# Will this change to a Trainium2 kernel pass its check?

The kernel runs 4 model parts in a row (eva02, gmlpl, whispd, pythia410) on the 8 cores of one Trainium2 chip. It is written with Tile and Bass and kept as a source tree under src/, which a build step joins into one file. The check builds it, runs it in the instruction-level simulator with the race detector on, and compares the outputs with a reference. The source before the change passes.

## The change

~~~diff
--- a/src/eva02/ffn.py
+++ b/src/eva02/ffn.py
@@ -23,12 +23,15 @@
     s.keep(hid, a.pairs[pair], p.silu[i % 2])
     s.keep(st, w.hid, w.hst)
     return hid, st
+def normalize(env, s, w, mv_ready):
+    wait(env.nc.vector, mv_ready)
+    for i in range(w.n):
+        t = s.dve(env.nc.vector.tensor_scalar(out=w.hid[:, i, :], in0=w.hid[:, i, :], scalar1=w.mv[:, i, 0:1], scalar2=w.mv[:, i, 1:2], op0=Alu.subtract, op1=Alu.mult))
+    s.keep(t, w.mv)
+    return t
 def norm_hidden(env, s, p, k, w, mv_ready, banks, free=None):
     nc, a = env.nc, env.arena
-    wait(nc.vector, mv_ready)
-    for i in range(w.n):
-        t = s.dve(nc.vector.tensor_scalar(out=w.hid[:, i, :], in0=w.hid[:, i, :], scalar1=w.mv[:, i, 0:1], scalar2=w.mv[:, i, 1:2], op0=Alu.subtract, op1=Alu.mult))
-    s.keep(t, w.mv)
+    t = normalize(env, s, w, mv_ready)
     wait(nc.tensor, t, free)
     ready = []
     for j in range(c.FFK):
--- /dev/null
+++ b/src/eva02/pieces.py
@@ -0,0 +1,36 @@
+from concourse.mybir import ActivationFunctionType as Act
+from src.common.section import wait
+from src.common.warm import BANK
+from src.eva02 import config as c
+class Pieces:
+    def __init__(self, env, p, k, w):
+        self.env, self.nc, self.p, self.k, self.w = env, env.nc, p, k, w
+    def down(self, fill):
+        for j in range(c.FFK):
+            fill.add(lambda s, j=j: self.turn_hidden(s, j))
+        for i in range(self.w.n):
+            for h in range(2):
+                fill.add(lambda s, i=i, h=h: self.down_half(s, i, h))
+    def turn_hidden(self, s, j):
+        nc, p, w = self.nc, self.p, self.w
+        ps = self.env.arena.bank16(BANK, w.n * 128, c.FFW)
+        for i in range(w.n):
+            tr = nc.tensor.transpose(ps[:, i * 128:(i + 1) * 128], w.hid[:, i, j * c.FFW:(j + 1) * c.FFW], self.k.ident[:])
+        t = s.pe(tr)
+        wait(nc.scalar, t)
+        u = s.act(nc.scalar.activation(out=w.hidt[:, j, :], in_=ps, func=Act.Identity, scale=p.cols2("g_hid", j), bias=p.cols2("b_hid", j)))
+        s.keep(t, w.hid, self.k.ident)
+        s.keep(u, w.hidt, p.cols2.cols)
+        return u
+    def down_half(self, s, i, h):
+        nc, p, w, cols = self.nc, self.p, self.w, slice(h * 512, (h + 1) * 512)
+        ps = self.env.arena.bank(BANK)
+        for j in range(c.FFK):
+            mm = nc.tensor.matmul(ps, lhsT=w.hidt[:, j, i * 128:(i + 1) * 128], rhs=p.wdown[:, j, cols], start=j == 0, stop=j == c.FFK - 1)
+        t = s.pe(mm)
+        wait(nc.scalar, t)
+        u = s.act(nc.scalar.copy(w.part[:, i, cols], ps))
+        s.keep(t, w.hidt, p.wdown)
+        s.keep(u, w.part)
+        return u
+
--- a/src/eva02/steps.py
+++ b/src/eva02/steps.py
@@ -49,8 +49,9 @@
             free = cols.turn(env, k.ident, s)
             s.keep(free, cols.cols, env.arena.pairs[3])
 def pieces(env, n):
-    with Section(env, "pieces") as s:
-        env.fill.put(s, n)
+    if n:
+        with Section(env, "pieces") as s:
+            env.fill.put(s, n)
 def attend(env, pipe, rounds=None):
     with Section(env, "eva_attend") as s:
         pipe.use(s)
@@ -91,6 +92,12 @@
         used = {}
         for i in slots:
             used[i] = ffn.down_slot(env, s, p, w, i, i % 2, ready, used.get(i - 2))
+def norm_hidden(env, k, p, wave):
+    w = p.w[wave]
+    with Section(env, f"eva_norm_{wave}") as s:
+        done, mv = shared_stats.collect(env, s, k, w.st_all, w.mv, w.n, 6, c.EPS)
+        s.keep(done, env.arena.pairs[3])
+        s.keep(ffn.normalize(env, s, w, mv), w.hid)
 def finish(env, k, p, wave, pair, idle=0):
     with Section(env, f"eva_out_{wave}") as s:
         warm(env, s, k, idle)
--- /dev/null
+++ b/src/gmlpl/pieces.py
@@ -0,0 +1,39 @@
+from concourse.mybir import AluOpType as Alu
+from src.common.section import wait
+from src.common.warm import BANK
+from src.gmlpl import config as c
+class Pieces:
+    def __init__(self, env, p, k, w):
+        self.env, self.nc, self.p, self.k, self.w = env, env.nc, p, k, w
+    def output(self, fill):
+        for m in range(c.CK):
+            fill.add(lambda s, m=m: self.mix(s, m))
+        for i in range(self.w.n):
+            for h in range(2):
+                fill.add(lambda s, i=i, h=h: self.partial(s, i, h))
+    def mix(self, s, m):
+        nc, p, w = self.nc, self.p, self.w
+        t0, t1, last = w.tokens.start, w.tokens.stop, w.tiles[-1]
+        ps = self.env.arena.bank(BANK, t1 - t0)
+        nc.tensor.matmul(ps, lhsT=self.k.ones[:], rhs=p.bpos[:, t0:t1], start=True, stop=False)
+        for j in range(last + 1):
+            lo = max(t0, j * 128)
+            mm = nc.tensor.matmul(ps[:, lo - t0:], lhsT=p.v[j][:, m * 128:(m + 1) * 128], rhs=p.wt[:, j, lo:t1], start=False, stop=j == last)
+        t = s.pe(mm)
+        wait(nc.vector, t, s.bank7)
+        u = s.dve(nc.vector.tensor_tensor(out=w.u[:, m, :], in0=ps, in1=w.u[:, m, :], op=Alu.mult))
+        s.keep(t, *p.v[:last + 1], p.wt, p.bpos, self.k.ones)
+        s.keep(u, w.u)
+        return u
+    def partial(self, s, i, h):
+        nc, p, w, cols = self.nc, self.p, self.w, slice(h * 384, (h + 1) * 384)
+        ps = self.env.arena.bank(BANK, 384)
+        for m in range(c.CK):
+            mm = nc.tensor.matmul(ps, lhsT=w.u[:, m, i * 128:(i + 1) * 128], rhs=p.wout[:, m, cols], start=m == 0, stop=m == c.CK - 1)
+        t = s.pe(mm)
+        wait(nc.scalar, t)
+        u = s.act(nc.scalar.copy(w.part[:, i, cols], ps))
+        s.keep(t, w.u, p.wout)
+        s.keep(u, w.part)
+        return u
+
--- a/src/gmlpl/steps.py
+++ b/src/gmlpl/steps.py
@@ -32,6 +32,12 @@
 def project_main(env, k, p, wave):
     with Section(env, f"gmlp_main_{wave}") as s:
         s.keep(project.main_half(env, s, p, p.w[wave], (2, 3, 4)), *env.arena.pairs[1:3])
+def norm_gate(env, k, p, wave):
+    w = p.w[wave]
+    with Section(env, f"gmlp_norm_{wave}") as s:
+        done, mv = shared_stats.collect(env, s, k, w.st_all, w.mv, w.n, 6, c.EPS)
+        s.keep(done, env.arena.pairs[3])
+        spatial.norm_gate(env, s, p, w, mv)
 def mix(env, k, p, wave, idle=0):
     w, pairs = p.w[wave], env.arena.pairs
     with Section(env, f"gmlp_mix_{wave}") as s:
--- a/src/pythia410/attention.py
+++ b/src/pythia410/attention.py
@@ -38,7 +38,7 @@
     wait(nc.vector, e)
     wait(nc.vector, s.dve(nc.vector.reciprocal(p.sum[:], p.sum[:])))
     u = s.dve(nc.vector.tensor_scalar(out=p.p[:], in0=p.p[:], scalar1=p.sum[:], scalar2=None, op0=Alu.mult))
-    warm(env, s, k, 12)
+    env.fill.put(s, 2) or warm(env, s, k, 12)
     pt, pn = env.arena.bank16(banks[1], n), env.arena.bank16(banks[2], n, 1)
     wait(nc.tensor, u)
     t0 = s.pe(nc.tensor.transpose(pt, p.p[:, 0:c.PAST], k.ident[:n, :n]))
--- a/src/pythia410/project.py
+++ b/src/pythia410/project.py
@@ -54,7 +54,7 @@
         mm = nc.tensor.matmul(ps, lhsT=p.ha[:, kt, :], rhs=p.wqkv[:, kt].rearrange("p a n -> p (a n)"), start=False, stop=kt == c.KT - 1)
     t = s.pe(mm)
     s.keep(t, p.ha, p.wqkv, p.bqkv, k.ones)
-    warm(env, s, k, 8)
+    env.fill.put(s, 2) or warm(env, s, k, 8)
     heads = ps[:, 0:256].rearrange("p (h e) -> p h e", h=4)
     out = p.qkv[:, 0:2, :].rearrange("p a (h e) -> p (a h) e", h=2)
     lo, hi = heads[:, :, 0:n], heads[:, :, n:2 * n]
--- a/src/pythia410/steps.py
+++ b/src/pythia410/steps.py
@@ -11,7 +11,7 @@
         warm(env, s, k, idle)
         t = p.cols.turn(env, k.ident, s)
         u = project.enter(env, s, p, k, y, 0)
-        warm(env, s, k, 16)
+        env.fill.put(s, 3) or warm(env, s, k, 16)
         prime(env, s, k, Act.Gelu_apprx_tanh)
         ha, hm = project.activations(env, s, p, k, (4, 6), u, t)
         got = project.qkv(env, s, p, k, 2, ha)
--- a/src/schedule.py
+++ b/src/schedule.py
@@ -9,10 +9,12 @@
 from src.eva02 import load as eload
 from src.eva02 import steps as eva
 from src.eva02.attention import Pipeline
+from src.eva02.pieces import Pieces as EvaPieces
 from src.eva02.plan import Plan as EvaPlan
 from src.gmlpl import config as gc
 from src.gmlpl import load as gload
 from src.gmlpl import steps as gmlp
+from src.gmlpl.pieces import Pieces as GmlpPieces
 from src.gmlpl.plan import Plan as GmlpPlan
 from src.pythia410 import cache as pcache
 from src.pythia410 import config as pc
@@ -95,18 +97,18 @@
     with meet(env, "a", w.mg[:]) as m:
         whisp.self_attend(env, k, w)
         m.gather(w.mix[:], STATS)
-    eva.pieces(env, 6)
-    assert not env.fill.left
-    with meet(env, "b", eb.land[:]) as m:
-        eva.down(env, k, e, "b", [0])
-        wload.output_weights(env, w, stream, "co")
-        eva.down(env, k, e, "b", [1, 2])
-        m.scatter(eb.part[:], a=16)
+    eva.pieces(env, len(env.fill.left))
+    wload.output_weights(env, w, stream, "co")
+    eva.norm_hidden(env, k, e, "b")
+    EvaPieces(env, e, k, eb).down(env.fill)
     with meet(env, "a", w.pays[:], env.y1[0:2]) as m:
         whisp.cross_attend(env, k, w)
         m.scatter(w.pay[:], "R (S a) n -> S a R n", a=wc.OWN)
         gmlp.finish(env, k, g, "a", ea.out, 1)
         m.gather(ga.out[:], TO_DRAM, a=16)
+    with meet(env, "b", eb.land[:]) as m:
+        eva.pieces(env, len(env.fill.left))
+        m.scatter(eb.part[:], a=16)
     gmlp.store(env, ga)
     with meet(env, "a", w.xn[:]) as m:
         whisp.join(env, k, w, idle=6)
@@ -131,24 +133,25 @@
     gmlp.project_main(env, k, g, "b")
     pythia.turn_keys(env, k, q, CHUNKS[:3])
     pload.keys(env, q, stream, CHUNKS[3:])
-    with meet(env, "b", gb.land[:]) as m:
-        gmlp.mix(env, k, g, "b")
-        gmlp.partials(env, k, g, "b")
-        m.scatter(gb.part[:], a=16)
+    gmlp.norm_gate(env, k, g, "b")
     pload.weights(env, q, stream)
     pload.values(env, q, stream)
     pcache.tables(env, q)
     pythia.turn_keys(env, k, q, CHUNKS[3:])
+    GmlpPieces(env, g, k, gb).output(env.fill)
     with meet(env, "a", q.land[:, 0, :]) as m:
         pythia.tokens(env, k, q, w.y)
         m.scatter(q.part[:], whisp.TO_OWNERS, a=pc.OWN)
-    with meet(env, "b", env.y1[2:4]) as m:
-        gmlp.finish(env, k, g, "b", eb.out, 1)
-        m.gather(gb.out[:], TO_DRAM, a=16)
+    with meet(env, "b", gb.land[:]) as m:
+        eva.pieces(env, len(env.fill.left))
+        m.scatter(gb.part[:], a=16)
     whisp.store(env, w)
     with meet(env, "a", q.y[:]) as m:
         pythia.finish(env, k, q, idle=8)
         m.gather(q.yown[:], whisp.TO_ALL)
+    with meet(env, "b", env.y1[2:4]) as m:
+        gmlp.finish(env, k, g, "b", eb.out, 1)
+        m.gather(gb.out[:], TO_DRAM, a=16)
     gmlp.store(env, gb)
     pythia.store(env, q)
 def run(tc, ins, outs):
--- a/src/whispd/cross_attention.py
+++ b/src/whispd/cross_attention.py
@@ -34,7 +34,11 @@
         for i in range(c.ST):
             mm = nc.tensor.matmul(out[:, h, :], lhsT=p.cpt[h % 2][:, i, :], rhs=p.cv[:, i, h * 64:(h + 1) * 64], start=i == 0, stop=i == c.ST - 1)
         valued.append(s.pe(mm))
-    scores(0), scores(1), turn(0), scores(2), values(0), turn(1), values(1), turn(2), values(2)
+    scores(0), scores(1)
+    env.fill.put(s, 2)
+    turn(0), scores(2), values(0), turn(1)
+    env.fill.put(s, 1)
+    values(1), turn(2), values(2)
     wait(nc.vector, expd)
     r = s.dve(nc.vector.reciprocal(p.sum[:], stats[:, 3:6]))
     wait(nc.vector, r, valued[-1])
--- a/src/whispd/steps.py
+++ b/src/whispd/steps.py
@@ -31,13 +31,14 @@
         ps = a.pair(0, 384, c.T)
         ticks = back(env, s, k, ps, c.T, p.mixt, p.wo, p.brow[0], [(k.ident[:c.T, :c.T], p.xb)], u)
         s.keep(ticks[-1], p.mixt, p.wo, p.brow[0], p.xb, k.ones)
-        warm(env, s, k, 9)
         t, low = norm_sum(env, s, p.ln[1], ps, ticks, p.hi, p.lo, p.xn)
+        env.fill.put(s, 3) or warm(env, s, k, 9)
         ready = turn(env, s, p, k, p.xn, p.ht, (4, 6), "g_c", "b_c", t)
         s.keep(ready, p.xn)
         prime(env, s, k, Act.Exp)
         qs = heads_t(env, s, p, p.q, p.wcq, p.ht, (2, 3), "b_cq", 0.125, ready=ready)
         s.keep(s.now("pe"), p.wcq, p.ht)
+        env.fill.put(s, 1)
         cross_attention.attend(env, s, p, k, [qs, low])
 def join(env, k, p, idle=0):
     a = env.arena
~~~

## Review

The change moves the eva02 and gmlpl down projections of wave b into fill pieces that are put inside whispd and pythia410 sections, with any left over put by eva.pieces, and it reorders the exchanges. How do the first 80 lines of src/schedule.py order the sections, loads and exchanges before the change?

~~~text
$ cat -n src/schedule.py | sed -n '1,80p'
1	from concourse import mybir
2	from concourse.mybir import dt
3	from src.common.constants import Constants
4	from src.common.env import Env
5	from src.common.exchange import SPREAD, STATS, meet
6	from src.common.stream import Stream
7	from src.common.warm import Fill
8	from src.eva02 import config as ec
9	from src.eva02 import load as eload
10	from src.eva02 import steps as eva
11	from src.eva02.attention import Pipeline
12	from src.eva02.plan import Plan as EvaPlan
13	from src.gmlpl import config as gc
14	from src.gmlpl import load as gload
15	from src.gmlpl import steps as gmlp
16	from src.gmlpl.plan import Plan as GmlpPlan
17	from src.pythia410 import cache as pcache
18	from src.pythia410 import config as pc
19	from src.pythia410 import load as pload
20	from src.pythia410 import steps as pythia
21	from src.pythia410.plan import Plan as PythiaPlan
22	from src.whispd import config as wc
23	from src.whispd import enter as wenter
24	from src.whispd import load as wload
25	from src.whispd import steps as whisp
26	from src.whispd.plan import Plan as WhispPlan
27	from src.whispd.source import Source
28	ZONES = (("const", 1792), ("front", 43520), ("main", 22528), ("wave_a", 33856), ("wave_b", 44288), ("side", 58496), ("link", 8192))
29	ORDERED = {mybir.EngineType.PE, mybir.EngineType.Activation, mybir.EngineType.DVE, mybir.EngineType.Pool}
30	TO_DRAM = "R (b a) d -> S b (R a) d"
31	CHUNKS = list(range(pc.B // pc.CHUNK))
32	def program(env, k, stream, e, g, w, q):
33	    ea, eb, ga, gb = e.w["a"], e.w["b"], g.w["a"], g.w["b"]
34	    pa, pb = Pipeline(env, e, k, "a", 2), Pipeline(env, e, k, "b", 2)
35	    e.cols2.clear(env)
36	    w.cols.clear(env)
37	    eload.first(env, e, stream)
38	    wload.mask(env, w)
39	    eload.second(env, e, stream)
40	    wload.source(env, w, stream)
41	    eva.project(env, k, e)
42	    eva.columns(env, k, e.cols2, w.cols)
43	    Source(env, w, k, env.fill)
44	    eload.third(env, e, stream)
45	    with meet(env, "a", ea.land[:]) as m:
46	        eva.attend(env, pa)
47	        m.scatter(ea.part[:], a=16)
48	    k.select(env)
49	    with meet(env, "a", ea.rows[:]) as m:
50	        eva.attend(env, pb, 3)
51	        eva.own_rows(env, k, e, "a", pb)
52	        m.gather(ea.xn[:], SPREAD, a=16)
53	    with meet(env, "b", eb.land[:]) as m:
54	        eva.attend(env, pb)
55	        m.scatter(eb.part[:], a=16)
56	    with meet(env, "a", ea.st_all[:]) as m:
57	        eva.gate(env, k, e, "a", idle=4)
58	        m.gather(ea.st_rows[:], STATS)
59	    gload.weights(env, g, stream, after=ea.ht)
60	    with meet(env, "b", eb.rows[:]) as m:
61	        eva.own_rows(env, k, e, "b", 2)
62	        m.gather(eb.xn[:], SPREAD, a=16)
63	    with meet(env, "a", ea.land[:]) as m:
64	        eva.down(env, k, e, "a")
65	        m.scatter(ea.part[:], a=16)
66	    wload.attention_weights(env, w, stream, after=ea.mv)
67	    eva.gate(env, k, e, "b", [0])
68	    with meet(env, "a", ga.rows[:], env.y0[0:2]) as m:
69	        eva.finish(env, k, e, "a", 2, idle=6)
70	        gmlp.norm_rows(env, g, "a", ea.out)
71	        m.gather(ga.xn[:], SPREAD, a=16)
72	        m.gather(ea.out[:], TO_DRAM, a=16)
73	    eva.gate(env, k, e, "b", [1])
74	    gmlp.ahead(env, k, g)
75	    with meet(env, "a", ga.st_all[:]) as m:
76	        gmlp.project_in(env, k, g, "a", main=False, idle=6)
77	        m.gather(ga.st_rows[:], STATS)
78	    wload.ffn_weights(env, w, stream, after=ga.ht)
79	    wenter.residual_rows(env, w)
80	    eva.store(env, ea)
~~~

Which bank do the fill pieces use, and what does put return and consume in src/common/warm.py?

~~~text
$ cat -n src/common/warm.py | sed -n '1,80p'
1	from src.common.section import wait
2	BANK = 7
3	def warm(env, s, k, n):
4	    if not n:
5	        return None
6	    from_ident = k.ident[:].unsqueeze(1).to_broadcast([128, 4, 128])
7	    wait(env.nc.tensor, s.bank7)
8	    for _ in range(n):
9	        mm = env.nc.tensor.matmul(env.arena.bank(BANK), lhsT=k.ident[:], rhs=from_ident, start=True, stop=True)
10	    t = s.pe(mm)
11	    s.keep(t, k.ident, *env.arena.homes([BANK]))
12	    return t
13	def prime(env, s, k, func):
14	    s.keep(s.act(env.nc.scalar.activation(out=k.prime[:], in_=k.ones[:, :1], func=func)), k.prime, k.ones)
15	class Fill:
16	    def __init__(self, env):
17	        self.env, self.left = env, []
18	    def add(self, work):
19	        self.left.append(work)
20	    def put(self, s, n=1):
21	        found = bool(self.left)
22	        for _ in range(min(n, len(self.left))):
23	            wait(self.env.nc.tensor, s.bank7)
24	            t = self.left.pop(0)(s)
25	            s.bank7 = [s.bank7, t]
26	            s.keep(t, *self.env.arena.homes([BANK]))
27	        return found
~~~

warm.py lines 18 to 27 showed that put takes each piece behind a tensor-engine wait on s.bank7 and returns whether pieces stood in the list. The hazards so far are stale wdown bytes, bank 7 order and the exchanges. Where does src/eva02/plan.py place the tiles of the eva02 pieces?

~~~text
$ cat -n src/eva02/plan.py | sed -n '1,80p'
1	from src.common.arena import BF16, F32
2	from src.common.columns import Columns
3	from src.common.norm import NormBuffers, STATS
4	from src.eva02 import config as c
5	class Plan:
6	    def __init__(self, env, k):
7	        a, s = env.arena, env.src
8	        t = a["front"].take
9	        self.x = [t(f"e_x{i}", [128, c.D]) for i in range(c.SLOTS)]
10	        self.xn = [t(f"e_xn{i}", [128, c.D]) for i in range(c.SLOTS)]
11	        self.ht = t("e_ht", [128, c.KT, c.TOKENS])
12	        self.wk, self.wq, self.wv = (t(f"e_w{n}", [128, c.KT, c.COLS]) for n in "kqv")
13	        self.cs = t("e_cs", [128, 2, c.SLOTS, 32])
14	        self.csx = t("e_csx", [128, 2, c.SLOTS, 128])
15	        self.raw = t("e_rawk", [128, c.TOKENS])
16	        self.ln1 = [NormBuffers(a["front"], f"e_ln1_{i}", 128, c.D, k.power) for i in range(c.SLOTS)]
17	        a["front"].rewind()
18	        self.wgu = t("e_wgu", [128, c.KT, 2, c.FF])
19	        self.wdown = t("e_wdown", [c.FFW, c.FFK, c.D])
20	        t = a["main"].take
21	        self.brow = [None, t("e_brow1", [1, c.D])]
22	        self.bgu = t("e_bgu", [1, 2, c.FF])
23	        self.silu = [t(f"e_silu{i}", [128, c.FF]) for i in range(2)]
24	        vec = [(n, s("eva02_" + n), 128) for n in ("g_m", "b_m")] + [(n, s("eva02_" + n), c.FFW) for n in ("g_hid", "b_hid")]
25	        self.cols2 = Columns(env, a["main"], "e2", 6, vec)
26	        env.main_free = a["main"].at
27	        self.brow[0] = t("e_brow0", [1, c.D])
28	        self.cos = t("e_cos", [128, c.TOKENS])
29	        self.sin = t("e_sin", [128, c.TOKENS])
30	        self.rot = t("e_rot", [128, 128])
31	        self.turnsin = [t("e_turnsin0", [128, c.TOKENS]), t("e_turnsin1", [128, 384])]
32	        self.bq8 = t("e_bq8", [128, 1], F32)
33	        self.kk = t("e_kk", [128, c.TOKENS])
34	        self.v = t("e_v", [128, c.SLOTS, c.COLS])
35	        self.neg = [t(f"e_neg{i}", [128, 1], F32) for i in range(2)]
36	        self.sum = [t(f"e_sum{i}", [128, 1], F32) for i in range(2)]
37	        self.p = [t(f"e_p{i}", [128, c.TOKENS]) for i in range(2)]
38	        self.pt = [t(f"e_pt{i}", [128, c.TOKENS]) for i in range(2)]
39	        self.wo = t("e_wo", [128, c.D])
40	        self.w = {w: Wave(env, a["wave_" + w], k, w) for w in c.WAVES}
41	        self.cols = Columns(env, a["main"], "e", 2, [(n, s("eva02_" + n), 128) for n in ("g_a", "b_a", "b_q", "b_k", "b_v")])
42	class Wave:
43	    def __init__(self, env, zone, k, w):
44	        t, n, own = zone.take, len(c.WAVES[w]), c.own_rows(w)
45	        self.name, self.slots, self.own, self.n = w, c.WAVES[w], own, n
46	        self.land = t(f"e_land_{w}", [128, n, c.D])
47	        self.rows = t(f"e_rows_{w}", [128, n, c.D])
48	        self.ht = t(f"e_ht2_{w}", [128, c.KT, n * 128])
49	        self.part = t(f"e_part_{w}", [128, n, c.D])
50	        self.raw = t(f"e_raw_{w}", [128, n * 128])
51	        self.q = t(f"e_q_{w}", [128, n * 128])
52	        self.mixt = t(f"e_mixt_{w}", [128, n * 128])
53	        self.xo = t(f"e_xo_{w}", [own, c.D])
54	        self.x1 = t(f"e_x1_{w}", [own, c.D], F32)
55	        self.xn = t(f"e_xn2_{w}", [own, c.D])
56	        self.ln = NormBuffers(zone, f"e_ln2_{w}", own, c.D, k.power)
57	        self.hid = t(f"e_hid_{w}", [128, n, c.FF])
58	        self.hst = t(f"e_hst_{w}", [128, n, STATS], F32)
59	        self.st_rows = t(f"e_str_{w}", [n * STATS, 128], F32)
60	        self.st_all = t(f"e_sta_{w}", [n * STATS, 8, 128], F32)
61	        self.mv = t(f"e_mv_{w}", [128, n, 2], F32)
62	        self.hidt = t(f"e_hidt_{w}", [c.FFW, c.FFK, n * 128])
63	        self.out = env.arena["link"].take(f"e_out_{w}", [own, c.D])
~~~

The diff moves the gmlpl pieces behind the pythia410 loads. Where does src/gmlpl/plan.py place v, wt, wout, bpos, u and part?

~~~text
$ cat -n src/gmlpl/plan.py | sed -n '1,80p'
1	from concourse import bass
2	from src.common.arena import BF16, F32
3	from src.common.columns import Columns
4	from src.common.norm import NormBuffers, STATS
5	from src.gmlpl import config as c
6	class Plan:
7	    def __init__(self, env, k):
8	        a, s = env.arena, env.src
9	        t = a["front"].take
10	        self.win = t("g_win", [128, c.KT, 2, c.CH])
11	        self.wout = t("g_wout", [128, c.CK, c.D])
12	        self.wpos = t("g_wpos", [128, c.TILES, c.TOKENS])
13	        self.wt = t("g_wt", [128, c.TILES, c.TOKENS])
14	        self.gs = t("g_gs", [128, c.CH])
15	        self.bs = t("g_bs", [128, c.CH])
16	        self.v = [t(f"g_v{i}", [128, c.CH]) for i in range(c.TILES)]
17	        t = a["link"].take
18	        self.bv = t("g_bv", [1, c.CH])
19	        self.bpos = t("g_bpos", [1, c.TOKENS])
20	        self.bout = t("g_bout", [1, c.D])
21	        me = env.rank_on(env.nc.sync)
22	        vec = [(n, s("gmlpl_" + n + "0"), 128) for n in ("g_a", "b_a")]
23	        vec += [("b_u", env.ins["gmlpl_b_in0"][bass.ds(me * c.CH, c.CH)], 128)]
24	        self.cols = Columns(env, a["link"], "g", 6, vec)
25	        for w in c.WAVES:
26	            a["wave_" + w].rewind()
27	        self.w = {w: Wave(env, a["wave_" + w], k, w) for w in c.WAVES}
28	        self.part3 = a["wave_a"].take("g_part3", [96, c.D])
29	class Wave:
30	    def __init__(self, env, zone, k, w):
31	        t, n = zone.take, len(c.WAVES[w])
32	        self.name, self.tiles, self.n = w, c.WAVES[w], n
33	        self.tokens = slice(self.tiles[0] * 128, self.tiles[-1] * 128 + 128)
34	        self.part = t(f"g_part_{w}", [128, n, c.D])
35	        self.xn = t(f"g_xn_{w}", [c.OWN, c.D])
36	        self.out = t(f"g_out_{w}", [c.OWN, c.D])
37	        self.ln = NormBuffers(zone, f"g_ln_{w}", c.OWN, c.D, k.power)
38	        self.rows = t(f"g_rows_{w}", [128, n, c.D])
39	        self.ht = t(f"g_ht_{w}", [128, c.KT, n * 128])
40	        self.land = t(f"g_land_{w}", [128, n, c.D])
41	        self.u = t(f"g_u_{w}", [128, c.CK, n * 128])
42	        self.vst = t(f"g_vst_{w}", [128, n, STATS], F32)
43	        self.st_rows = t(f"g_str_{w}", [n * STATS, 128], F32)
44	        self.st_all = t(f"g_sta_{w}", [n * STATS, 8, 128], F32)
45	        self.mv = t(f"g_mv_{w}", [128, n, 2], F32)
~~~

Schedule lines 138 to 140 call pload.weights, pload.values and pcache.tables, which stand before the gmlpl pieces in the change. Where does src/pythia410/plan.py place them?

~~~text
$ cat -n src/pythia410/plan.py | sed -n '1,80p'
1	from src.common.arena import BF16, F32
2	from src.common.columns import Columns
3	from src.common.norm import NormBuffers
4	from src.pythia410 import config as c
5	class Plan:
6	    def __init__(self, env, k):
7	        a, s = env.arena, env.src
8	        t = a["wave_b"].take
9	        self.kt = t("p_kt", [128, c.B, c.KEYS])
10	        self.kc = [t(f"p_kc{i}", [128, c.CHUNK, c.COLS]) for i in range(c.RING)]
11	        self.qd = a["wave_a"].take("p_qd", [128, c.B, 2 * c.B])
12	        a["front"].rewind()
13	        t = a["front"].take
14	        self.vc = t("p_vc", [128, c.B, c.COLS])
15	        self.wqkv = t("p_wqkv", [128, c.KT, 3, c.COLS])
16	        self.wo = t("p_wo", [128, c.D])
17	        self.wup = t("p_wup", [128, c.KT, c.FF])
18	        self.wdown = t("p_wdown", [128, c.FK, c.D])
19	        self.bqkv = t("p_bqkv", [1, 3, c.COLS])
20	        self.cs = t("p_cs", [c.B, 2, c.ROT])
21	        self.tab = t("p_tab", [c.B, 2, 4, c.ROT])
22	        self.hid = t("p_hid", [128, c.FK, c.B])
23	        self.ha = t("p_ha", [128, c.KT, c.B])
24	        self.hm = t("p_hm", [128, c.KT, c.B])
25	        self.ln = NormBuffers(a["front"], "p_ln", c.B, c.D, k.power)
26	        vec = [(n, s("pythia410_" + n), 128) for n in ("g_a", "b_a", "g_m", "b_m", "b_up")]
27	        self.cols = Columns(env, a["front"], "p", 6, vec)
28	        a["wave_a"].rewind()
29	        t = a["wave_a"].take
30	        self.brow = [t(f"p_brow{i}", [1, c.D]) for i in range(2)]
31	        self.x = t("p_x", [c.B, c.D])
32	        self.xn = t("p_xn", [c.B, c.D])
33	        self.rt = t("p_rt", [c.B, 4, 4, c.ROT], F32)
34	        self.qkv = t("p_qkv", [c.B, 3, c.COLS])
35	        self.vt = t("p_vt", [128, c.B])
36	        self.neg = t("p_neg", [2 * c.B, 1], F32)
37	        self.sum = t("p_sum", [2 * c.B, 1], F32)
38	        self.p = t("p_p", [2 * c.B, c.KEYS])
39	        self.pt = t("p_pt", [128, 2 * c.B])
40	        self.pn = t("p_pn", [1, 2 * c.B])
41	        self.new = t("p_new", [128, c.B], F32)
42	        self.mixt = t("p_mixt", [128, c.B])
43	        self.part = t("p_part", [c.B, c.D])
44	        self.land = t("p_land", [c.B, 1, c.D])
45	        self.yown = t("p_yown", [c.OWN, c.D])
46	        self.y = t("p_y", [c.B, c.D])
~~~

The plans showed the front zone holding e_wgu and e_wdown, then g_win to g_v, with pythia410 rewinding it to start p_vc to p_cols; p_kt is taken from wave_b, which pythia410/plan.py does not rewind. Which constants in the config files size these tiles?

~~~text
$ grep -rnE '^[A-Z_, ]+ = ' src
src/gmlpl/config.py:2:D = 768
src/gmlpl/config.py:3:KT = D // 128
src/gmlpl/config.py:4:CH = 384
src/gmlpl/config.py:5:CK = CH // 128
src/gmlpl/config.py:6:INNER = 3072
src/gmlpl/config.py:7:TILES = 4
src/gmlpl/config.py:8:TOKENS = 128 * TILES
src/gmlpl/config.py:9:EPS = 1e-5
src/gmlpl/config.py:10:WAVES = {"a": (0, 1), "b": (2, 3)}
src/gmlpl/config.py:11:OWN = 32
src/gmlpl/config.py:12:SHARDS = {"gmlpl_g_s0": (ALL8,), "gmlpl_b_s0": (ALL8,), "gmlpl_w_out0": (ALL8, None)}
src/schedule.py:28:ZONES = (("const", 1792), ("front", 43520), ("main", 22528), ("wave_a", 33856), ("wave_b", 44288), ("side", 58496), ("link", 8192))
src/schedule.py:29:ORDERED = {mybir.EngineType.PE, mybir.EngineType.Activation, mybir.EngineType.DVE, mybir.EngineType.Pool}
src/schedule.py:30:TO_DRAM = "R (b a) d -> S b (R a) d"
src/schedule.py:31:CHUNKS = list(range(pc.B // pc.CHUNK))
src/common/norm.py:4:STATS = 6
src/common/warm.py:2:BANK = 7
src/common/arena.py:3:WIDTH = {BF16: 2, F32: 4, U8: 1}
src/common/arena.py:4:BASE = 16512
src/common/arena.py:5:TOP = 229312
src/common/arena.py:6:HOME = (0, 0, 1, 1, 2, 2, 3, 4)
src/common/stream.py:1:RING = 12
src/common/env.py:4:CORES = 8
src/common/env.py:5:GROUPS = [list(range(CORES))]
src/common/env.py:6:AX = mybir.AxisListType
src/common/exchange.py:3:SCATTER = "R (S a) b n -> S (R a) b n"
src/common/exchange.py:4:SPREAD = "R (b a) n -> S (R a) b n"
src/common/exchange.py:5:STATS = "R p f -> S p R f"
src/whispd/config.py:3:D = 768
src/whispd/config.py:4:KT = D // 128
src/whispd/config.py:5:T = 96
src/whispd/config.py:6:HALF = 48
src/whispd/config.py:7:OWN = 12
src/whispd/config.py:8:HEADS = 3
src/whispd/config.py:9:HD = 64
src/whispd/config.py:10:COLS = HEADS * HD
src/whispd/config.py:11:GROUPS = ((0, 128), (128, 64))
src/whispd/config.py:12:SRC = 768
src/whispd/config.py:13:ST = SRC // 128
src/whispd/config.py:14:FF = 384
(84 lines in all)
~~~

pload.weights and values in schedule lines 138 to 139 write pythia410 tiles. Which tiles does each function of src/pythia410/load.py fill?

~~~text
$ cat -n src/pythia410/load.py | sed -n '1,60p'
1	from src.pythia410 import config as c
2	def piece(env, name, tile, first, n):
3	    past = env.src(f"pythia410_{name}_past")
4	    return [(tile, tile[:, (0 if name == "k" else first):(n if name == "k" else first + n), h * c.HD:(h + 1) * c.HD], past[first:first + n, h].rearrange("b s e -> s b e")) for h in range(2)]
5	def keys(env, p, stream, chunks, after=None):
6	    stream.load(*[piece(env, "k", p.kc[i % c.RING], i * c.CHUNK, c.CHUNK) for i in chunks], after=after)
7	def values(env, p, stream, after=None):
8	    stream.load(*[piece(env, "v", p.vc, i, c.B // 2) for i in (0, c.B // 2)], after=after)
9	def weights(env, p, stream, after=None):
10	    s = env.src
11	    by_k = lambda n: s("pythia410_w_" + n).rearrange("(k p) n -> p k n", p=128)
12	    small = p.cols.loads() + [(p.cs, p.cs[:, i, :], env.ins["pythia410_" + n][0].partition_broadcast(c.B)) for i, n in enumerate(("cos", "sin"))]
13	    small += [(p.bqkv, p.bqkv[:, i, :], s("pythia410_b_" + n).unsqueeze(0)) for i, n in enumerate(("q", "k", "v"))]
14	    stream.load(
15	        small,
16	        [(p.wqkv, p.wqkv[:, :, i, :], by_k(n)) for i, n in enumerate(("q", "k", "v"))],
17	        [(p.wup, p.wup[:], by_k("up"))],
18	        [(p.wdown, p.wdown[:], by_k("down"))],
19	        [(p.wo, p.wo[:], s("pythia410_w_o"))],
20	        [(p.brow[i], p.brow[i][:], s("pythia410_b_" + n).unsqueeze(0)) for i, n in enumerate(("o", "down"))], after=after)
~~~

The printed lines stop at line 14 of src/whispd/config.py and show no constant of eva02 or pythia410. Which constants does src/eva02/config.py set for D, KT, FF, FFW and FFK?

~~~text
$ grep -rnE = src/eva02/config.py
1:ORDER = (1, 2, 3, 4, 0)
2:SLOTS = len(ORDER)
3:TOKENS = 128 * SLOTS
4:D = 1024
5:KT = D // 128
6:HEADS = 2
7:HD = 64
8:COLS = HEADS * HD
9:FF = 336
10:FFK, FFW = 3, 112
11:EPS = 1e-6
12:WAVES = {"a": (0, 1), "b": (2, 3, 4)}
13:ALL8 = ("core_a", "core_b", "hbm")
14:SHARDS = {
~~~

The front zone of pythia410 starts with p_vc of B by COLS. Which constants does src/pythia410/config.py set for B, COLS, KT, FF, FK, ROT and D?

~~~text
$ grep -rnE = src/pythia410/config.py
1:ALL8 = ("core_a", "core_b", "hbm")
2:D = 1024
3:KT = D // 128
4:B = 48
5:OWN = 6
6:HD = 64
7:COLS = 128
8:PAST = 128
9:KEYS = PAST + 1
10:FF = 512
11:FK = FF // 128
12:ROT = 8
13:EPS = 1e-5
14:CHUNK = 8
15:RING = 3
16:SHARDS = {
~~~

Terms now known: e_wgu 8*2*336*2=10752, e_wdown 3*1024*2=6144, g_win 6*2*384*2=9216, so g_wout starts at 26112 of front, if gmlpl follows eva02; p_vc 12288, p_wqkv 6144, p_wo 2048, p_wup 8192 reach 28672. In what order does run build the plans?

~~~text
$ cat -n src/schedule.py | sed -n '154,185p'
154	def run(tc, ins, outs):
155	    env = Env(tc, ins, outs, ZONES)
156	    nc = env.nc
157	    env.y0 = nc.dram_tensor("y0_all", [ec.SLOTS, 128, ec.D], dt.bfloat16)
158	    env.y1 = nc.dram_tensor("y1_all", [gc.TILES, 128, gc.D], dt.bfloat16)
159	    with tc.manual_schedule(engines=ORDERED):
160	        k = Constants(env, env.arena["const"])
161	        stream, env.fill = Stream(env), Fill(env)
162	        e, g, w = EvaPlan(env, k), GmlpPlan(env, k), WhispPlan(env, k)
163	        q = PythiaPlan(env, k)
164	        program(env, k, stream, e, g, w, q)
~~~

schedule.py lines 162 to 163 confirm eva02, gmlpl, whispd, then pythia410; 26112+4608=30720 ends g_wout, while p_wup spans 20480 to 28672. Bank 7 is another open hazard, for the eva02 pieces in the whispd section. Which banks do scores, turn and values of src/whispd/cross_attention.py use?

~~~text
$ cat -n src/whispd/cross_attention.py | sed -n '1,60p'
1	from concourse.mybir import AluOpType as Alu
2	from concourse.mybir import ActivationFunctionType as Act
3	from src.common.arena import BF16
4	from src.common.env import AX
5	from src.common.section import wait
6	from src.whispd import config as c
7	def attend(env, s, p, k, queries):
8	    nc, a = env.nc, env.arena
9	    stats = p.pay[:, c.COLS // 2:]
10	    out = a.bank(6, c.COLS, c.T).rearrange("p (h e) -> p h e", h=c.HEADS)
11	    scored, expd, turned, copied = [], [], [], []
12	    def scores(h):
13	        g, r = c.head_rows(h)
14	        ps = a.pair(h % 2, 384, c.T)
15	        wait(nc.tensor, queries, expd[h - 2] if h > 1 else None)
16	        for i in range(2):
17	            mm = nc.tensor.matmul(ps[:, i, :], lhsT=p.q[g][r:r + 64, :], rhs=p.ckt[g][r:r + 64, i * 384:(i + 1) * 384], start=True, stop=True)
18	        scored.append(s.pe(mm))
19	        wait(nc.vector, scored[h])
20	        top = s.dve(nc.vector.tensor_reduce(out=stats[:, h:h + 1], in_=ps, axis=AX.XY, op=Alu.max, negate=True))
21	        wait(nc.scalar, top, turned[h - 2] if h > 1 else None)
22	        expd.append(s.act(nc.scalar.activation(out=p.cp[h % 2][:].rearrange("p (i n) -> p i n", i=2), in_=ps, func=Act.Exp, bias=stats[:, h:h + 1], accum_out=stats[:, 3 + h:4 + h])))
23	    def turn(h):
24	        pt = a.bank16(4 + h % 2, c.ST * c.T).rearrange("p (s t) -> p s t", s=c.ST)
25	        wait(nc.tensor, expd[h], copied[h - 2] if h > 1 else None)
26	        for i in range(c.ST):
27	            tr = nc.tensor.transpose(pt[:, i, :], p.cp[h % 2][:, i * 128:(i + 1) * 128], k.ident[:c.T, :c.T])
28	        turned.append(s.pe(tr))
29	        wait(nc.vector, turned[h], valued[h - 2] if h > 1 else None)
30	        copied.append(s.dve(nc.vector.tensor_copy(p.cpt[h % 2][:], pt)))
31	    valued = []
32	    def values(h):
33	        wait(nc.tensor, copied[h])
34	        for i in range(c.ST):
35	            mm = nc.tensor.matmul(out[:, h, :], lhsT=p.cpt[h % 2][:, i, :], rhs=p.cv[:, i, h * 64:(h + 1) * 64], start=i == 0, stop=i == c.ST - 1)
36	        valued.append(s.pe(mm))
37	    scores(0), scores(1), turn(0), scores(2), values(0), turn(1), values(1), turn(2), values(2)
38	    wait(nc.vector, expd)
39	    r = s.dve(nc.vector.reciprocal(p.sum[:], stats[:, 3:6]))
40	    wait(nc.vector, r, valued[-1])
41	    done = s.dve(nc.vector.tensor_tensor(out=p.pay[:, :c.COLS // 2].bitcast(BF16).rearrange("p (h e) -> p h e", h=c.HEADS), in0=out, in1=p.sum[:].unsqueeze(2).to_broadcast([c.T, c.HEADS, 64]), op=Alu.mult))
42	    s.keep(valued[-1], *p.q, *p.ckt, p.cv, *p.cp, *p.cpt, k.ident)
43	    s.keep(done, p.pay, p.sum, *a.pairs)
44	    return done
45	def join(env, s, p):
46	    nc = env.nc
47	    stats = p.pays[:, :, c.COLS // 2:].rearrange("p (i j) s -> p i j s", i=2)
48	    neg, tot = stats[:, :, :, 0:3], stats[:, :, :, 3:6]
49	    view = lambda i, n: p.fm[:, i, :n * 12].rearrange("p (i j s) -> p i j s", i=n, j=4)
50	    low, w, den = view(0, 1), view(1, 2), view(2, 1)
51	    both = [c.OWN, 2, 4, 3]
52	    def dve(inst):
53	        t = s.dve(inst)
54	        wait(nc.vector, t)
55	        return t
56	    dve(nc.vector.tensor_tensor(out=low, in0=neg[:, 0:1], in1=neg[:, 1:2], op=Alu.min))
57	    t = dve(nc.vector.tensor_tensor(out=w, in0=low.to_broadcast(both), in1=neg, op=Alu.subtract))
58	    wait(nc.scalar, t)
59	    wait(nc.vector, s.act(nc.scalar.activation(out=p.fm[:, 1, :], in_=p.fm[:, 1, :], func=Act.Exp)))
60	    dve(nc.vector.tensor_tensor(out=w, in0=w, in1=tot, op=Alu.mult))
~~~

cross_attention.py lines 10, 14 and 24 use bank 6, pairs 0 and 1, and banks 4 and 5, leaving bank 7 free there. An end of the gmlpl reads before the pythia410 loads would avoid the overlap. Which lines of src write or read wout, wt or wpos?

~~~text
$ grep -rnE '\.(wout|wt|wpos)\b' src
src/gmlpl/output.py:11:            mm = nc.tensor.matmul(ps[:, h, :], lhsT=w.u[:, m, tokens], rhs=p.wout[:, m, h * 384:(h + 1) * 384], start=m == 0, stop=m == c.CK - 1)
src/gmlpl/output.py:20:    s.keep(t, w.u, p.wout)
src/gmlpl/plan.py:11:        self.wout = t("g_wout", [128, c.CK, c.D])
src/gmlpl/plan.py:12:        self.wpos = t("g_wpos", [128, c.TILES, c.TOKENS])
src/gmlpl/plan.py:13:        self.wt = t("g_wt", [128, c.TILES, c.TOKENS])
src/gmlpl/load.py:7:    stream.load([(p.wpos, p.wpos[:], s("gmlpl_w_pos0").rearrange("(i p) n -> p i n", p=128))], win, after=after)
src/gmlpl/load.py:15:    stream.load(rows, p.cols.loads(), [(p.wout, p.wout[:], s("gmlpl_w_out0").rearrange("(j p) n -> p j n", p=128))])
src/gmlpl/spatial.py:12:            tr = nc.tensor.transpose(ps[:, (i - j) * 128:(i - j + 1) * 128], p.wpos[:, i, j * 128:(j + 1) * 128], k.ident[:])
src/gmlpl/spatial.py:14:        done.append(s.act(nc.scalar.copy(p.wt[:, j, j * 128:], ps)))
src/gmlpl/spatial.py:15:        diag = p.wt[:, j, j * 128:(j + 1) * 128]
src/gmlpl/spatial.py:18:    s.keep(s.now("pe"), p.wpos, k.ident)
src/gmlpl/spatial.py:19:    s.keep(t, p.wt)
src/gmlpl/spatial.py:47:            mm = nc.tensor.matmul(ps[:, lo - t0:], lhsT=p.v[j][:, m * 128:(m + 1) * 128], rhs=p.wt[:, j, lo:t1], start=False, stop=j == last)
src/gmlpl/spatial.py:51:    s.keep(t, *p.v[:last + 1], p.wt, p.bpos, k.ones)
~~~

src/gmlpl/load.py line 15 and spatial.py line 14 are the writes of wout and wt in the grep over src. Does the changed kernel read g_wt and g_wout after the pythia410 weights took their bytes?

## Verdict

1. The change moves the wave-b gmlpl mix and output matmuls from before pload.weights (schedule.py lines 134 to 138) into fill pieces inside pythia410 sections, after pload.weights, values and tables.
2. Front zone, from its start: e_wgu 10752, e_wdown 6144, g_win 9216; g_wout is therefore 26112 to 30720, g_wpos (4096) to 34816, g_wt to 38912. gmlpl does not rewind front; pythia410/plan.py line 12 does: p_vc 12288, p_wqkv 6144, p_wo 2048, p_wup 8192 ends at 28672, p_wdown 8192 at 36864.
3. p_wup and p_wdown thus cover all of g_wout, and p_wdown covers the first 2048 bytes of g_wt. Formerly the readers stood ahead of the load. Now mix reads wt[:, 0, 256:512], bytes 35328 to 35840, after p_wdown was written. The grep shows no second load of wout and no later rewrite of wt. This risk weighs most and likely fires: bad read.
4. Bank 7: cross_attention.py uses bank 6, pairs 0 and 1, and banks 4 and 5; warm.py lines 23 to 26 order pieces. The eva pieces precede pload.weights and pload.values, so e_wdown is still intact.
5. Open: collective order across the reordered meets, weighed as less likely.

Forecast: bad read.

## The check

~~~text
tile_stack_eva02_gmlpl_whispd_pythia410.py: 50 modules, 2430 lines
E   concourse.bass_interp.WorkerFailure: Worker process crashed during simulation: 1 (exit code 1), 2 (exit code 1), 3 (exit code 1), 4 (exit code 1), 5 (exit code 1), 6 (exit code 1), 8 (exit code 1)
E   Worker 1 raised RuntimeError: Attempt to read data for sbuf tensor timed_kernel/g_wt_212 (id: 114) accessed memory that's potentially conflicting with
E     - timed_kernel/p_wdown_323 (debug: Some(OpDebugInfo(OpDebugInfoData { op_name: None, tensorizer_id: None, filename: Some("tile_stack_eva02_gmlpl_whispd_pythia410.py"), lineno: Some(103), bass_funcname: Some("common_arena__Zone.take"), kernel_name: Some("test_tile_stack_eva02_gmlpl_whispd_pythia410:timed_kernel"), 
E    [len(self.mem_ids) = 251]
E   caused by RuntimeError: in instruction I-3209: OpDebugInfo(OpDebugInfoData { op_name: None, tensorizer_id: None, filename: Some("tile_stack_eva02_gmlpl_whispd_pythia410.py"), lineno: Some(664), bass_funcname: Some("gmlpl_pieces__Pieces.mix"), kernel_name: Some("test_tile_stack_eva02_gmlpl_whispd_pythia410:timed_kernel"), 
E   (The other workers' errors are in this exception's `raised`, and on stderr.)
1 failed
~~~

## Finding the cause

The run named g_wt read in Pieces.mix against p_wdown, so the answer was bad read. A cure could place p_wup and p_wdown in the side zone. Which tiles do the clear and tables of src/pythia410/cache.py write?

~~~text
$ cat -n src/pythia410/cache.py | sed -n '1,60p'
1	from concourse.mybir import AluOpType as Alu
2	from src.common.section import wait
3	from src.pythia410 import config as c
4	def turn_keys(env, s, p, k, chunks, banks, free=None):
5	    nc = env.nc
6	    done = []
7	    for n, i in enumerate(chunks):
8	        kc = p.kc[i % c.RING]
9	        ps = env.arena.bank16(banks[n % len(banks)], c.CHUNK * 128).rearrange("p (b s) -> p b s", b=c.CHUNK)
10	        wait(nc.tensor, free if n < len(banks) else done[n - len(banks)])
11	        for b in range(c.CHUNK):
12	            tr = nc.tensor.transpose(ps[:, b, :], kc[:, b, :], k.ident[:])
13	        t = s.pe(tr)
14	        s.keep(t, kc, k.ident)
15	        dst = p.kt[:, i * c.CHUNK:(i + 1) * c.CHUNK, 0:c.PAST]
16	        if n % 2:
17	            wait(nc.scalar, t)
18	            done.append(s.act(nc.scalar.copy(dst, ps)))
19	        else:
20	            wait(nc.vector, t)
21	            done.append(s.dve(nc.vector.tensor_copy(dst, ps)))
22	    s.keep(done, p.kt, *env.arena.homes(banks))
23	    return done
24	def clear(env, p):
25	    env.nc.vector.memset(p.qd[:], 0.0)
26	def tables(env, p):
27	    nc, n = env.nc, c.ROT
28	    both = [c.B, 2, 2, n]
29	    nc.gpsimd.tensor_scalar(out=p.tab[:, :, 0:2, :], in0=p.cs[:].unsqueeze(2).to_broadcast(both), scalar1=0.125, scalar2=None, op0=Alu.mult)
30	    nc.gpsimd.tensor_copy(p.tab[:, :, 2:4, :], p.cs[:].unsqueeze(2).to_broadcast(both))
~~~

Side starts with w_wckv, w_wqkv, w_wcq and w_wup of whispd. Which lines of src/whispd use these tiles?

~~~text
$ grep -rnE '\.(wckv|wqkv|wcq|wup|wdown)\b|def ' src/whispd
src/whispd/self_attention.py:9:def project(env, s, p, k, ready, free=None):
src/whispd/self_attention.py:11:    keys = heads_t(env, s, p, p.kt, p.wqkv[:, :, 0, :], p.ht, (0, 1), "b_k", ready=ready, free=free)
src/whispd/self_attention.py:13:    queries = heads_t(env, s, p, p.q, p.wqkv[:, :, 1, :], p.ht, (2, 3), "b_q", 0.125, cols=mine)
src/whispd/self_attention.py:17:        mm = nc.tensor.matmul(ps, lhsT=p.ht[:, kt, :], rhs=p.wqkv[:, kt, 2, :], start=False, stop=kt == c.KT - 1)
src/whispd/self_attention.py:21:    s.keep(t, p.ht, p.wqkv, p.bv, k.ones)
src/whispd/self_attention.py:23:def attend(env, s, p, k, keys, queries, values):
src/whispd/self_attention.py:59:def turn_mix(env, s, p, k, bank, free=None):
src/whispd/config.py:24:def head_rows(h):
src/whispd/source.py:6:    def __init__(self, env, p, k, fill):
src/whispd/source.py:15:    def turn(self, s, kt):
src/whispd/source.py:26:    def keys(self, s, g, h):
src/whispd/source.py:30:            mm = nc.tensor.matmul(ps, lhsT=p.wckv[:, kt, 0, x:x + m], rhs=p.memt[:, kt, cols], start=kt == 0, stop=kt == c.KT - 1)
src/whispd/source.py:34:        s.keep(t, p.wckv, p.memt)
src/whispd/source.py:37:    def values(self, s, i):
src/whispd/source.py:42:            mm = nc.tensor.matmul(ps, lhsT=p.memt[:, kt, i * 128:(i + 1) * 128], rhs=p.wckv[:, kt, 1, :], start=False, stop=kt == c.KT - 1)
src/whispd/source.py:46:        s.keep(t, p.memt, p.wckv, self.k.ones, p.bv)
src/whispd/plan.py:6:    def __init__(self, env, k):
src/whispd/plan.py:9:        self.wckv = t("w_wckv", [128, c.KT, 2, c.COLS])
src/whispd/plan.py:10:        self.wqkv = t("w_wqkv", [128, c.KT, 3, c.COLS])
src/whispd/plan.py:11:        self.wcq = t("w_wcq", [128, c.KT, c.COLS])
src/whispd/plan.py:12:        self.wup = t("w_wup", [128, c.KT, c.FF])
src/whispd/plan.py:13:        self.wdown = t("w_wdown", [128, c.FK, c.D])
src/whispd/plan.py:41:    def tokens(self, env, k):
src/whispd/steps.py:11:def enter_rows(env, k, p, bias, pair, idle=0):
src/whispd/steps.py:15:def self_attend(env, k, p, idle=0):
src/whispd/steps.py:26:def cross_attend(env, k, p, idle=0):
src/whispd/steps.py:39:        qs = heads_t(env, s, p, p.q, p.wcq, p.ht, (2, 3), "b_cq", 0.125, ready=ready)
src/whispd/steps.py:40:        s.keep(s.now("pe"), p.wcq, p.ht)
src/whispd/steps.py:43:def join(env, k, p, idle=0):
src/whispd/steps.py:59:def feed_forward(env, k, p, idle=0):
src/whispd/steps.py:69:def finish(env, k, p, idle=0):
src/whispd/steps.py:82:def store(env, p):
src/whispd/enter.py:5:def residual_rows(env, p):
src/whispd/enter.py:9:def own_rows(env, s, p, k, bias, pair, free=None):
src/whispd/block.py:6:def halves(t):
src/whispd/block.py:8:def turn(env, s, p, k, src, dst, banks, gain, bias, ready, free=None):
src/whispd/block.py:27:def norm_sum(env, s, buf, ps, ticks, hi, lo, xn):
src/whispd/block.py:36:def heads_t(env, s, p, dst, w, ht, banks, name, scale=1.0, cols=None, ready=None, free=None):
src/whispd/block.py:50:def back(env, s, k, ps, rows, at, w, row, residuals, ready, free=None):
src/whispd/ffn.py:4:def up(env, s, p, banks, ready, free=None):
(62 lines in all)
~~~

The new tiles behind p_wo would lie lower in front, and Columns takes rows and cols. What does src/common/columns.py size, clear and load?

~~~text
$ cat -n src/common/columns.py | sed -n '1,45p'
1	from src.common.arena import BF16, F32
2	from src.common.section import wait
3	class Columns:
4	    def __init__(self, env, zone, prefix, bank, vectors):
5	        self.first, n, self.widths = {}, 0, {}
6	        for name, ap, width in vectors:
7	            self.first[name], self.widths[name] = n, width
8	            n += ap.shape[0] // width
9	        assert n <= 128
10	        self.rows = zone.take(f"{prefix}_rows", [n, 128], BF16)
11	        self.cols = zone.take(f"{prefix}_cols", [128, n], F32)
12	        self.n, self.bank, self.vectors = n, bank, vectors
13	    def clear(self, env):
14	        env.nc.vector.memset(self.rows[:], 0.0)
15	    def loads(self):
16	        out = []
17	        for name, ap, width in self.vectors:
18	            k, at = ap.shape[0] // width, self.first[name]
19	            out.append((self.rows, self.rows[at:at + k, :width], ap.rearrange("(k w) -> k w", w=width)))
20	        return out
21	    def load(self, env):
22	        if any(v[2] < 128 for v in self.vectors):
23	            self.clear(env)
24	        for _, out, src in self.loads():
25	            env.nc.sync.dma_start(out=out, in_=src)
26	    def turn(self, env, ident, s=None):
27	        nc = env.nc
28	        ps = env.arena.bank16(self.bank, self.n)
29	        tr = nc.tensor.transpose(ps, self.rows[:], ident[:self.n, :self.n])
30	        if s is None:
31	            nc.vector.tensor_copy(self.cols[:], ps)
32	            return None
33	        t = s.pe(tr)
34	        s.keep(t, ident)
35	        wait(nc.vector, t)
36	        t = s.dve(nc.vector.tensor_copy(self.cols[:], ps))
37	        s.keep(t, self.rows)
38	        return t
39	    def block(self, name, n):
40	        return self.cols[:, self.first[name]:self.first[name] + n]
41	    def __call__(self, name, j=0, rows=None):
42	        at = self.first[name] + j
43	        return self.cols[:rows or self.widths[name], at:at + 1]
~~~

NormBuffers also takes bytes in front, with parts that the earlier grep did not show. What does src/common/norm.py take for p_ln with 1024 columns?

~~~text
$ cat -n src/common/norm.py | sed -n '1,30p'
1	from concourse.mybir import AluOpType as Alu
2	from src.common.arena import F32
3	from src.common.section import wait
4	STATS = 6
5	def chunks(n, most=512):
6	    parts = -(-n // most)
7	    while n % parts:
8	        parts += 1
9	    return parts, n // parts
10	class NormBuffers:
11	    def __init__(self, zone, name, rows, n, power):
12	        self.power = power
13	        parts, _ = chunks(n)
14	        self.rows = rows
15	        self.st = zone.take(f"{name}_st", [rows, parts, STATS], F32)
16	        self.mv = zone.take(f"{name}_mv", [rows, 2], F32)
17	def power(env, s, x, eps, power, ready):
18	    nc = env.nc
19	    wait(nc.gpsimd, ready)
20	    wait(nc.gpsimd, s.pool(nc.gpsimd.tensor_scalar(out=x, in0=x, scalar1=eps, scalar2=None, op0=Alu.add)))
21	    return s.pool(nc.gpsimd.tensor_tensor(out=x, in0=x, in1=power, op=Alu.pow))
22	def row_stats(env, s, buf, src, eps, ready=None):
23	    nc = env.nc
24	    if not isinstance(src, list):
25	        parts, width = chunks(src.shape[-1])
26	        src = [(src[:, i * width:(i + 1) * width], ready) for i in range(parts)]
27	    buf.read = []
28	    for i, (piece, tick) in enumerate(src):
29	        wait(nc.vector, tick)
30	        t = s.dve(nc.vector.bn_stats(out=buf.st[:, i, :], in_=piece))
~~~

Moving p_wup and p_wdown leaves p_wqkv, p_wo and the small tiles over e_wdown and g_win. Which lines of src/gmlpl use win, gs and bs, and in which functions?

~~~text
$ grep -rnE '\.(win|gs|bs|bpos|v)\b|^def ' src/gmlpl
src/gmlpl/output.py:4:def partial(env, s, p, w, tokens, rows, pair, out, ready, free=None):
src/gmlpl/output.py:22:def own_rows(env, s, p, k, w, x, pair, free=None):
src/gmlpl/project.py:5:def gate_half(env, s, p, k, w, ready, free=None):
src/gmlpl/project.py:14:            mm = nc.tensor.matmul(ps, lhsT=w.ht[:, kt, i * 128:(i + 1) * 128], rhs=p.win[:, kt, 1, :], start=False, stop=kt == c.KT - 1)
src/gmlpl/project.py:16:        g = s.act(nc.scalar.activation(out=p.v[tile][:], in_=ps, func=Act.Gelu_apprx_tanh))
src/gmlpl/project.py:19:        st = s.dve(nc.vector.bn_stats(out=w.vst[:, i, :], in_=p.v[tile][:]))
src/gmlpl/project.py:20:        s.keep(st, p.v[tile])
src/gmlpl/project.py:21:    s.keep(s.now("pe"), p.bv, k.ones, w.ht, p.win)
src/gmlpl/project.py:23:def main_half(env, s, p, w, banks, free=None):
src/gmlpl/project.py:30:            mm = nc.tensor.matmul(ps, lhsT=p.win[:, kt, 0, m * 128:(m + 1) * 128], rhs=w.ht[:, kt, :], start=kt == 0, stop=kt == c.KT - 1)
src/gmlpl/project.py:34:    s.keep(t, w.ht, p.win)
src/gmlpl/plan.py:10:        self.win = t("g_win", [128, c.KT, 2, c.CH])
src/gmlpl/plan.py:14:        self.gs = t("g_gs", [128, c.CH])
src/gmlpl/plan.py:15:        self.bs = t("g_bs", [128, c.CH])
src/gmlpl/plan.py:16:        self.v = [t(f"g_v{i}", [128, c.CH]) for i in range(c.TILES)]
src/gmlpl/plan.py:19:        self.bpos = t("g_bpos", [1, c.TOKENS])
src/gmlpl/steps.py:8:def ahead(env, k, p):
src/gmlpl/steps.py:15:def norm_rows(env, p, wave, x):
src/gmlpl/steps.py:18:def project_in(env, k, p, wave, idle=0, main=True):
src/gmlpl/steps.py:32:def project_main(env, k, p, wave):
src/gmlpl/steps.py:35:def norm_gate(env, k, p, wave):
src/gmlpl/steps.py:41:def mix(env, k, p, wave, idle=0):
src/gmlpl/steps.py:54:def partials(env, k, p, wave):
src/gmlpl/steps.py:60:def finish(env, k, p, wave, x, pair):
src/gmlpl/steps.py:64:def store(env, w):
src/gmlpl/enter.py:3:def norm_own(env, s, w, x, ready=None):
src/gmlpl/pieces.py:18:        nc.tensor.matmul(ps, lhsT=self.k.ones[:], rhs=p.bpos[:, t0:t1], start=True, stop=False)
src/gmlpl/pieces.py:21:            mm = nc.tensor.matmul(ps[:, lo - t0:], lhsT=p.v[j][:, m * 128:(m + 1) * 128], rhs=p.wt[:, j, lo:t1], start=False, stop=j == last)
src/gmlpl/pieces.py:25:        s.keep(t, *p.v[:last + 1], p.wt, p.bpos, self.k.ones)
src/gmlpl/load.py:3:def weights(env, p, stream, after=None):
src/gmlpl/load.py:6:    win = [(p.win, p.win[:, :, i, :], by_k(s("gmlpl_w_in0")[:, bass.ds(me * c.CH + i * c.INNER, c.CH)])) for i in (1, 0)]
src/gmlpl/load.py:10:        (p.bpos, p.bpos[:], s("gmlpl_b_pos0").rearrange("a b -> b a")),
src/gmlpl/load.py:12:        (p.gs, p.gs[:], s("gmlpl_g_s0").partition_broadcast(128)),
src/gmlpl/load.py:13:        (p.bs, p.bs[:], s("gmlpl_b_s0").partition_broadcast(128)),
src/gmlpl/spatial.py:4:def turn_positions(env, s, p, k, banks, free=None):
src/gmlpl/spatial.py:21:def norm_gate(env, s, p, w, ready):
src/gmlpl/spatial.py:26:        v = p.v[tile][:]
src/gmlpl/spatial.py:29:        t = s.dve(nc.vector.tensor_tensor(out=v, in0=v, in1=p.gs[:], op=Alu.mult))
src/gmlpl/spatial.py:31:        out.append(s.dve(nc.vector.tensor_tensor(out=v, in0=v, in1=p.bs[:], op=Alu.add)))
src/gmlpl/spatial.py:32:        s.keep(out[-1], p.v[tile])
(45 lines in all)
~~~

The rest of src/whispd/steps.py decides when the ffn weights of whispd are last read. Which sections do feed_forward and finish open, and what do they read?

~~~text
$ cat -n src/whispd/steps.py | sed -n '20,90p'
20	        s.keep(t, p.xb)
21	        ready = turn(env, s, p, k, p.xn, p.ht, (4, 6), "g_a", "b_a", t)
22	        s.keep(ready, p.xn)
23	        prime(env, s, k, Act.Exp)
24	        got = self_attention.project(env, s, p, k, ready)
25	        self_attention.attend(env, s, p, k, *got)
26	def cross_attend(env, k, p, idle=0):
27	    a = env.arena
28	    with Section(env, "whisp_cross") as s:
29	        warm(env, s, k, idle)
30	        u = self_attention.turn_mix(env, s, p, k, 5)
31	        ps = a.pair(0, 384, c.T)
32	        ticks = back(env, s, k, ps, c.T, p.mixt, p.wo, p.brow[0], [(k.ident[:c.T, :c.T], p.xb)], u)
33	        s.keep(ticks[-1], p.mixt, p.wo, p.brow[0], p.xb, k.ones)
34	        t, low = norm_sum(env, s, p.ln[1], ps, ticks, p.hi, p.lo, p.xn)
35	        env.fill.put(s, 3) or warm(env, s, k, 9)
36	        ready = turn(env, s, p, k, p.xn, p.ht, (4, 6), "g_c", "b_c", t)
37	        s.keep(ready, p.xn)
38	        prime(env, s, k, Act.Exp)
39	        qs = heads_t(env, s, p, p.q, p.wcq, p.ht, (2, 3), "b_cq", 0.125, ready=ready)
40	        s.keep(s.now("pe"), p.wcq, p.ht)
41	        env.fill.put(s, 1)
42	        cross_attention.attend(env, s, p, k, [qs, low])
43	def join(env, k, p, idle=0):
44	    a = env.arena
45	    with Section(env, "whisp_join") as s:
46	        warm(env, s, k, idle)
47	        warm(env, s, k, 9)
48	        prime(env, s, k, Act.Exp)
49	        t = cross_attention.join(env, s, p)
50	        u = cross_attention.turn_mix(env, s, p, k, 4, t)
51	        ps = a.pair(0, 384, c.OWN)
52	        mine = k.own[c.OWN][:]
53	        ticks = back(env, s, k, ps, c.OWN, p.cmixt, p.wco, p.brow[1], [(mine, p.hi), (mine, p.lo)], u)
54	        s.keep(ticks[-1], p.cmixt, p.wco, p.brow[1], p.hi, p.lo, k.own[c.OWN], k.ones)
55	        warm(env, s, k, 9)
56	        t, low = norm_sum(env, s, p.ln[2], ps, ticks, p.oh, p.ol, p.xn2)
57	        s.keep(t, p.xn2)
58	        s.keep(low, a.pairs[0])
59	def feed_forward(env, k, p, idle=0):
60	    with Section(env, "whisp_ffn") as s:
61	        warm(env, s, k, idle)
62	        ready = turn(env, s, p, k, p.xn, p.ht, (4, 6), "g_m", "b_m", None)
63	        s.keep(s.now("pe"), p.xn)
64	        prime(env, s, k, Act.Gelu_apprx_tanh)
65	        hid = ffn.up(env, s, p, (0, 1, 2), ready)
66	        warm(env, s, k, 2)
67	        ffn.down_partial(env, s, p, 2, hid, ready)
68	        s.keep(hid, env.arena.pairs[0], env.arena.pairs[1])
69	def finish(env, k, p, idle=0):
70	    nc, a = env.nc, env.arena
71	    with Section(env, "whisp_out") as s:
72	        warm(env, s, k, idle)
73	        ps = a.pair(0, 384, c.OWN)
74	        eye = k.ident[:c.OWN, :c.OWN]
75	        ticks = sum_rows(env, s, k, ps, p.land, c.OWN, 1, c.OWN, bias=p.brow[2][:], residual=[(eye, p.oh), (eye, p.ol)])
76	        s.keep(ticks[-1], p.land, p.oh, p.ol, p.brow[2], k.picks[c.OWN][0], k.ident, k.ones)
77	        wait(nc.vector, ticks[0])
78	        x = s.dve(nc.vector.tensor_copy(p.y2own[:, 0:384], ps[:, 0, :]))
79	        wait(nc.scalar, ticks[1])
80	        y = s.act(nc.scalar.copy(p.y2own[:, 384:768], ps[:, 1, :]))
81	        s.keep([x, y], p.y2own, a.pairs[0])
82	def store(env, p):
83	    env.nc.sync.dma_start(out=env.outs[2][:, :], in_=p.y[:])
~~~

cache.py line 25 clears p_qd of wave_a. The whispd grep shows w_wckv read in source.py and w_wqkv in self_attention.project, which steps.py line 24 calls; line 39 uses w_wcq and line 65 calls ffn.up. Does the run pass with p_wup and p_wdown at the start of side?

The message names g_wt, read by Pieces.mix, against p_wdown. The gmlpl plan puts g_wout at front bytes 26112 to 30720 and g_wt at 34816 to 38912; pythia410/plan.py line 12 rewinds front, so p_wup takes 20480 to 28672 and p_wdown 28672 to 36864. Before the change mix and partials of wave b ran at schedule.py lines 135 and 136, ahead of pload.weights at line 138. The change queues them with GmlpPieces(env, g, k, gb).output(env.fill), and they run inside pythia.tokens, after that load has written p_wdown over g_wt[:, 0, 256:512] (35328 to 35840) and both tiles over g_wout. The pieces need gmlpl and pythia410 weights alive together.

~~~diff
--- a/src/pythia410/plan.py
+++ b/src/pythia410/plan.py
@@ -14,8 +14,9 @@
         self.vc = t("p_vc", [128, c.B, c.COLS])
         self.wqkv = t("p_wqkv", [128, c.KT, 3, c.COLS])
         self.wo = t("p_wo", [128, c.D])
-        self.wup = t("p_wup", [128, c.KT, c.FF])
-        self.wdown = t("p_wdown", [128, c.FK, c.D])
+        a["side"].rewind()
+        self.wup = a["side"].take("p_wup", [128, c.KT, c.FF])
+        self.wdown = a["side"].take("p_wdown", [128, c.FK, c.D])
         self.bqkv = t("p_bqkv", [1, 3, c.COLS])
         self.cs = t("p_cs", [c.B, 2, c.ROT])
         self.tab = t("p_tab", [c.B, 2, 4, c.ROT])
~~~

The kernel likely passes: p_wup and p_wdown fill side bytes 0 to 16384, over w_wckv, w_wqkv, w_wcq and w_wup, whose reads end with whisp_ffn. The rest of the pythia410 front tiles end below g_wout at 26112. The exchange order is the remaining doubt.

~~~text
tile_stack_eva02_gmlpl_whispd_pythia410.py: 50 modules, 2431 lines
Relative error of output 0 in the simulator: 5.332e-03
Relative error of output 1 in the simulator: 6.440e-03
Relative error of output 2 in the simulator: 7.941e-03
Relative error of output 3 in the simulator: 8.376e-03
1 passed
~~~

## Why

In src/pythia410/plan.py, front is rewound, so p_wdown takes its bytes 28672 to 36864, over the start of g_wt at 34816. The change runs the wave-b mix as fill pieces inside pythia.tokens, after pload.weights in src/schedule.py, which loads p_wdown. The failing run bears this out: it stopped in Pieces.mix, reading g_wt, with p_wdown named as conflicting. With p_wup and p_wdown placed at the start of side, the check passed. That patch moved both tiles together, so the runs do not isolate their overlap with g_wout, which the offsets also show. In the two versions that passed, p_wdown was not loaded over g_wt before the wave-b mix read it, by order in the source before the change and by placement in the patched kernel; in the version that failed, it was.

Read before the verdict: src/schedule.py:1-80, src/common/warm.py:1-80, src/eva02/plan.py:1-80, src/gmlpl/plan.py:1-80, src/pythia410/plan.py:1-80, src/pythia410/load.py:1-60, src/schedule.py:154-185, src/whispd/cross_attention.py:1-60.
